# Will this change to a Trainium2 kernel pass its check?

The kernel runs 3 model parts in a row (loftr, citri, dsdec) on the 8 cores of one Trainium2 chip. It is written with Tile and Bass and kept as a source tree under src/, which a build step joins into one file. The check builds it, runs it in the instruction-level simulator with the race detector on, and compares the outputs with a reference. The source before the change passes.

## The change

~~~diff
--- a/src/citri/pool.py
+++ b/src/citri/pool.py
@@ -4,7 +4,7 @@
 from src.common.sync import wait
 from src.common.vectors import add_bias, of
 MEAN, SQUEEZE, EXCITE, ROWS = 0, 1, 3, (0, 3)
-def run(k, s):
+def run(k, s, piece):
     nc, v = k.nc, k.nc.vector
     ps = k.bank16(SQUEEZE)[:, 0:128]
     wait(v, s.pe(nc.tensor.transpose(ps, k["land_hsum"][:, :], k["ident"][:, :])))
@@ -20,10 +20,12 @@
     m = s.dve(v.scalar_tensor_tensor(k["mean16"][:, :], k["mean"][:, :], 1.0 / 1024, of(k, "citri_b_down0", 0, CHUNKS),
                                      ALU.mult, ALU.add))
     sq, ex = k.bank(SQUEEZE)[:, 0:1], k.bank(EXCITE)[:, 0:CHUNKS]
+    piece()
     wait(nc.tensor, m)
     m = chain(k, sq, [(k["w_sq"][:, c, :], k["mean16"][:, c:c + 1]) for c in range(CHUNKS)])
     wait(nc.scalar, s.pe(m))
     m = s.act(nc.scalar.activation(k["squeezed"][:, :], sq.to_broadcast([128, 128]), ACT.Relu, bias=of(k, "citri_b_sq0")))
+    piece()
     wait(nc.tensor, m)
     for c in range(CHUNKS):
         m = nc.tensor.matmul(ex[:, c:c + 1], k["w_ex"][:, 128 * c:128 * c + 128], k["squeezed"][:, 0:1], start=True, stop=True)
@@ -31,6 +33,7 @@
     m = s.dve(v.tensor_tensor(k["gate"][:, :], ex, of(k, "citri_b_ex0", 0, CHUNKS), ALU.add))
     wait(nc.scalar, m)
     m = s.act(nc.scalar.activation(k["gate"][:, :], k["gate"][:, :], ACT.Sigmoid))
+    piece()
     wait(v, m)
     return last, s.dve(v.tensor_tensor(k["gls"][:, :], k["gate"][:, :], of(k, "citri_ls0", 0, CHUNKS), ALU.mult))
 def rows(k, s):
--- a/src/dsdec/run.py
+++ b/src/dsdec/run.py
@@ -10,16 +10,14 @@
         cache.pieces(k, s, numbers, engines)
         warm.spin(k, spins, bank=cache.SPIN)
 def beside_states(k):
-    lists = cache.touched(range(4))
-    with Section(k, "cache_a", pe=lists["pe"] + " vec_rows2 b5", act=lists["act"], dve=lists["dve"] + " vecs2 b5") as s:
-        cache.pieces(k, s, range(4))
-        s.early(vectors.turn(k, s, vectors.SECOND, "vec_rows2", "vecs2", 5), "vecs2")
-        warm.spin(k, 9, bank=cache.SPIN)
+    with Section(k, "beside_states", pe="vec_rows2 ident ones b4 b5", dve="vecs2 b5") as s:
+        vectors.turn(k, s, vectors.SECOND, "vec_rows2", "vecs2", 5)
+        warm.spin(k, 8, bank=cache.SPIN)
 def turn_behind_norm(k):
-    with Section(k, "cache_b", pe="lat3 lat4 ident ones b3 b5 b6 b7", act="latT b7", dve="latT b5 b6") as s:
-        for i, engine, bank in ((7, "dve", 6), (8, "act", 7), (9, "dve", 5)):
+    with Section(k, "cache_b", pe="lat1 lat2 lat3 ident ones b3 b4 b5 b6 b7", act="latT b4 b7", dve="latT b5 b6") as s:
+        for i, engine, bank in ((3, "dve", 6), (4, "act", 7), (5, "dve", 5), (6, "act", 4)):
             cache.piece(k, s, i, engine, (), bank)
-        warm.spin(k, 3, bank=3)
+        warm.spin(k, 1, bank=3)
 def turn_uk(k):
     with Section(k, "dsdec_uk", pe="w_uk ident b6 b7", act="ukT b7", dve="ukT b6") as s:
         cache.keys_up(k, s)
@@ -29,13 +27,17 @@
 def query(k):
     with Section(k, "dsdec_query",
                  pe="ones land_hsum parts w_sq mean16 squeezed w_ex sqT ident hT1 w_qd0 w_qd1 w_kv qn ukT qnT qr "
-                    "b0 b1 b3 b4 b5 b6 b7",
-                 act="vecs2 squeezed gate xdT sqT qnT msg_q b1 b5 b6",
-                 dve="parts mean vecs2 mean16 gate gls y48 x48 xdT hT1 small qn kvs turns qc qs qr msg_q b0 b1 b3 b4 b7",
+                    "lat3 lat4 b0 b1 b2 b3 b4 b5 b6 b7",
+                 act="vecs2 squeezed gate xdT sqT qnT msg_q latT b1 b5 b6",
+                 dve="parts mean vecs2 mean16 gate gls y48 x48 xdT hT1 small qn kvs turns qc qs qr msg_q latT b0 b1 b3 b4 b5 b7",
                  pool="small half") as s:
-        last, gate = pool.run(k, s)
+        spare = iter(((7, "dve", 4), (8, "dve", 5), (9, "act", 6)))
+        def piece():
+            i, engine, bank = next(spare)
+            cache.piece(k, s, i, engine, (), bank)
+        last, gate = pool.run(k, s, piece)
         s.early(last, "w_down0 w_down1 w_down2 w_down3")
-        warm.spin(k, 6, bank=5)
+        warm.spin(k, 3, bank=2)
         absorb.run(k, s, *project.run(k, s, finish.kept(k, s, gate)))
 def wait_for_queries(k):
     lists = cache.touched(BESIDE_QUERIES)
--- a/src/loftr/keys.py
+++ b/src/loftr/keys.py
@@ -3,52 +3,61 @@
 from src.common.sync import wait
 from src.common.vectors import add_bias
 from src.loftr.config import CHUNKS, HEAD, ROWS, TAIL
-TILES = {"a": (0, ROWS), "b": (ROWS, TAIL)}
 BANKS = {"ka": 2, "kb": 3, "va": 4, "vb": 5}
+STATE = (0, 1, 6, 7)
+def groups(k, what):
+    return [(k.bank(BANKS[what])[TAIL * c:TAIL * c + TAIL, 0:128], slice(128 * c, 128 * c + 128)) for c in range(CHUNKS)]
 def project(k, s, what, ready):
-    first, rows = TILES[what[1]]
-    out, weight = k.bank(BANKS[what])[0:rows, :], k["w_" + what[0]]
+    weight = k["w_" + what[0]]
     wait(k.nc.tensor, *ready)
-    return s.pe(chain(k, out, [(k["hT"][:, c, first:first + rows], weight[:, c, :]) for c in range(CHUNKS)], start=False))
+    if what[1] == "a":
+        return s.pe(chain(k, k.bank(BANKS[what]), [(k["hT"][:, c, 0:ROWS], weight[:, c, :]) for c in range(CHUNKS)], start=False))
+    for c in range(CHUNKS):
+        for out, cols in groups(k, what):
+            m = k.nc.tensor.matmul(out, k["hT"][:, c, ROWS:ROWS + TAIL], weight[:, c, cols], start=False, stop=c == CHUNKS - 1)
+    return s.pe(m)
 def biases(k):
     for what, bank in BANKS.items():
-        rows = TILES[what[1]][1]
-        add_bias(k, k.bank(bank)[0:rows, :], "loftr_b_" + what[0], rows=rows)
+        if what[1] == "a":
+            add_bias(k, k.bank(bank), "loftr_b_" + what[0])
+        else:
+            for out, cols in groups(k, what):
+                add_bias(k, out, "loftr_b_" + what[0], rows=TAIL, cols=cols)
 def run(k, s, ready):
-    nc = k.nc
+    nc, v = k.nc, k.nc.vector
     done = {what: project(k, s, what, ready if what == "ka" else ()) for what in BANKS}
+    z = {"a": k.bank(BANKS["ka"]), "b": k.bank(BANKS["kb"])[:, 0:128]}
     low, expd, key = {}, {}, {}
-    for t, (_, rows) in TILES.items():
-        wait(nc.vector, done["k" + t])
-        low[t] = s.dve(nc.vector.tensor_scalar(k["km" + t][0:rows, :], k.bank(BANKS["k" + t])[0:rows, :], 0.0, None, ALU.min))
+    for t in "ab":
+        wait(v, done["k" + t])
+        low[t] = s.dve(v.tensor_scalar(k["km" + t][:, :], z[t], 0.0, None, ALU.min))
         wait(nc.scalar, low[t])
-        expd[t] = s.act(nc.scalar.activation(k["ke" + t][0:rows, :], k["km" + t][0:rows, :], ACT.Exp))
-    for t, (_, rows) in TILES.items():
-        wait(nc.vector, expd[t])
-        key[t] = s.dve(nc.vector.scalar_tensor_tensor(k["k" + t][0:rows, :], k.bank(BANKS["k" + t])[0:rows, :], 1.0,
-                                                      k["ke" + t][0:rows, :], ALU.add, ALU.max))
+        expd[t] = s.act(nc.scalar.activation(k["ke" + t][:, :], k["km" + t][:, :], ACT.Exp))
+    for t in "ab":
+        wait(v, expd[t])
+        key[t] = s.dve(v.scalar_tensor_tensor(k["k" + t][:, :], z[t], 1.0, k["ke" + t][:, :], ALU.add, ALU.max))
     wait(nc.scalar, done["va"])
     va = s.act(nc.scalar.copy(k["vxa"][:, :, 0:HEAD], k.bank(BANKS["va"]).rearrange("p (h e) -> p h e", e=HEAD)))
-    wait(nc.vector, done["vb"])
-    vb = s.dve(nc.vector.tensor_copy(k["vxb"][0:TAIL, :, 0:HEAD], k.bank(BANKS["vb"])[0:TAIL, :].rearrange("p (h e) -> p h e", e=HEAD)))
+    wait(v, done["vb"])
+    vb = s.dve(v.tensor_copy(k["vxb"][:, :, 0:HEAD], k.bank(BANKS["vb"])[:, 0:128].rearrange("p (h e) -> p h e", e=HEAD)))
     state(k, s, (key["a"], va), (key["b"], vb))
 def state(k, s, ready_a, ready_b):
-    nc = k.nc
-    out = [k.bank(b)[:, 0:260].rearrange("p (c n) -> p c n", c=2) for b in (0, 1)]
-    for t, ready in (("a", ready_a), ("b", ready_b)):
-        rows = TILES[t][1]
-        wait(nc.tensor, *ready)
-        for i in range(CHUNKS):
-            m = nc.tensor.matmul(out[i // 2][:, i % 2, :], k["k" + t][0:rows, 128 * i:128 * i + 128],
-                                 k["vx" + t][0:rows, 2 * i:2 * i + 2, :], start=t == "a" and i % 2 == 0,
-                                 stop=t == "b", skip_group_check=True)
-            if t == "b" and i % 2:
-                wait(nc.scalar if i == 3 else nc.vector, s.pe(m))
+    nc, out = k.nc, [k.bank(b)[:, 0:2 * (HEAD + 1)] for b in STATE]
+    wait(nc.tensor, *ready_a)
+    for i in range(CHUNKS):
+        nc.tensor.matmul(out[i], k["ka"][:, 128 * i:128 * i + 128], k["vxa"][:, 2 * i:2 * i + 2, :], start=True, stop=False)
+    wait(nc.tensor, *ready_b)
+    for i in range(CHUNKS):
+        rows = slice(TAIL * i, TAIL * i + TAIL)
+        m = nc.tensor.matmul(out[i], k["kb"][rows, :], k["vxb"][rows, :, :], start=False, stop=True)
+    m = s.pe(m)
     part = k["part"][:, :].rearrange("p (c n) -> p c n", c=CHUNKS)
-    for half in range(2):
+    wait(nc.vector, m)
+    wait(nc.scalar, m)
+    for i in (0, 2, 1, 3):
         for lo, cols in ((0, slice(0, 65)), (64, slice(65, 130))):
-            to, source = part[lo:lo + 64, 2 * half:2 * half + 2, :], out[half][lo:lo + 64, :, cols]
-            if half:
+            to, source = part[lo:lo + 64, i, :], out[i][lo:lo + 64, cols]
+            if i > 1:
                 s.act(nc.scalar.copy(to, source))
             else:
                 s.dve(nc.vector.tensor_copy(to, source))
--- a/src/loftr/norm_in.py
+++ b/src/loftr/norm_in.py
@@ -8,11 +8,12 @@
     a = norms.centre(k, s, outa, xa, k["stat_a"], root_a)
     b = norms.centre(k, s, outb, xb, k["stat_b"][0:SIDE], root_b)
     return a, b
-def turned(k, s, a, b, out, gain, bias, banks, ready_a, ready_b):
+def turned(k, s, a, b, out, gain, bias, banks, ready_a, ready_b, between=lambda: None):
     nc, marks = k.nc, []
     views = [k.bank16(bank)[:, 0:2 * TOKENS].rearrange("p (c t) -> p c t", c=2) for bank in banks]
     wait(nc.tensor, ready_a)
     turn.blocks(k, lambda c: views[c // 2][:, c % 2, 0:ROWS], a, range(4))
+    between()
     wait(nc.tensor, ready_b)
     for half, engine in enumerate((nc.vector, nc.scalar)):
         wait(engine, s.pe(turn.blocks(k, lambda c: views[half][:, c % 2, ROWS:TOKENS], b, (2 * half, 2 * half + 1), slice(0, SIDE))))
@@ -20,8 +21,8 @@
         affine = turn.affine_act if c > 1 else turn.affine_dve
         marks.append(affine(k, s, out[:, c, :], views[c // 2][:, c % 2, :], of(k, gain, c), of(k, bias, c)))
     return marks[1], marks[3]
-def first(k, s, a, b, *vectors):
+def first(k, s, a, b, vectors, between):
     for engine in (k.nc.scalar, k.nc.vector):
-        wait(engine, *vectors)
-    return turned(k, s, k["xna"], k["xnb"], k["hT"], "loftr_g_a", "loftr_b_a", (0, 1), a, b)
+        wait(engine, vectors)
+    return turned(k, s, k["xna"], k["xnb"], k["hT"], "loftr_g_a", "loftr_b_a", (0, 1), a, b, between)
 
--- a/src/loftr/plan.py
+++ b/src/loftr/plan.py
@@ -14,16 +14,16 @@
         Slot("land_state", (128, 8, LAND), BF16, w, 7392, "load", "state"),
         Slot("sx", (128, CHUNKS, 130), BF16, w, 11552, "load", "mix"),
         Slot("vxa", (128, HEADS, 65), BF16, w, 13600, "load", "keys"),
-        Slot("vxb", (128, HEADS, 65), BF16, w, 14656, "load", "keys"),
+        Slot("vxb", (128, 2, 65), BF16, w, 14656, "load", "keys"),
         Slot("ka", (128, 512), BF16, w, 15712, "keys", "keys"),
-        Slot("kb", (128, 512), BF16, w, 16736, "keys", "keys"),
+        Slot("kb", (128, 128), BF16, w, 16736, "keys", "keys"),
         Slot("mixT", (128, CHUNKS, TOKENS), BF16, w, 17760, "mix", "attn_out"),
         Slot("x2a", (128, 512), F32, w, 19136, "attn_out", "mlp"),
         Slot("x2b", (128, 512), F32, w, 21184, "attn_out", "mlp"),
         Slot("kma", (128, 512), F32, w, 23232, "keys", "keys"),
         Slot("kea", (128, 512), BF16, w, 25280, "keys", "keys"),
-        Slot("kmb", (128, 512), F32, w, 26304, "keys", "keys"),
-        Slot("keb", (128, 512), BF16, w, 28352, "keys", "keys"),
+        Slot("kmb", (128, 128), F32, w, 26304, "keys", "keys"),
+        Slot("keb", (128, 128), BF16, w, 28352, "keys", "keys"),
         Slot("qm", (128, CHUNKS, TOKENS), F32, w, 23232, "query", "query"),
         Slot("qe", (128, CHUNKS, TOKENS), BF16, w, 25984, "query", "query"),
         Slot("mixa", (128, 512), BF16, w, 23232, "mix", "mix"),
--- a/src/loftr/run.py
+++ b/src/loftr/run.py
@@ -8,26 +8,27 @@
 def front(k):
     with Section(k, "loftr_front",
                  pe="ones vec_rows tap_rows xna xnb hT ident pick bias w_k w_v ka kb vxa vxb b0 b1 b2 b3 b4 b5 b6 b7",
-                 act="primed half hT vecs kma kea kmb keb vxa part b1 b4",
-                 dve="xa xb stats statsb stat_a stat_b xna xnb vecs hT kma kmb kea keb ka kb vxb part b0 b2 b3 b5 b7",
+                 act="primed half hT vecs kma kea kmb keb vxa b1 b4 b6 b7",
+                 dve="xa xb stats statsb stat_a stat_b xna xnb vecs hT kma kmb kea keb ka kb vxb b0 b1 b2 b3 b5 b7",
                  pool="stat_a stat_b half") as s:
         warm.prime(k, s, ACT.Exp)
         warm.spin(k, 13, bank=6)
         normed = norm_in.normed(k, s, k["xa"][:, :], k["xb"][0:SIDE, :], k["xna"][:, :], k["xnb"][0:SIDE, :])
         early = vectors.turn(k, s, vectors.FIRST, "vec_rows", "vecs", 7)
+        warm.spin(k, 3, bank=6)
+        ready = norm_in.first(k, s, *normed, early, lambda: warm.spin(k, 2, bank=6))
         keys.biases(k)
         warm.spin(k, 3, bank=6)
-        ready = norm_in.first(k, s, *normed, early)
-        warm.spin(k, 2, bank=6)
-        s.early(vectors.turn(k, s, vectors.TAPS, "tap_rows", "taps", 7, early), "taps")
-        warm.spin(k, 2, bank=6)
         keys.run(k, s, ready)
+        s.early(("act", s.count["act"]), "part")
+        s.early(("dve", s.count["dve"]), "part")
+        s.early(vectors.turn(k, s, vectors.TAPS, "tap_rows", "taps", 5), "taps")
 def queries(k):
     with Section(k, "loftr_query", pe="hT w_q b2 b3", act="qm qe", dve="vecs b_q1 qm qe qT b2 b3") as s:
         query.run(k, s)
 def middle(k):
     with Section(k, "loftr_middle",
-                 pe="land_state ident sx qT mixa mixb mixT xa xb pick bias1 x2na x2nb h2T hidT xT_lo xT_hi un lat2 lat3 ones "
+                 pe="land_state ident sx qT mixa mixb mixT xa xb pick bias1 x2na x2nb h2T hidT xT_lo xT_hi un lat0 lat1 ones "
                     "b0 b1 b2 b3 b4 b5 b6 b7",
                  act="primed half sx mixT x2a x2b h2T hidT xT_hi edges cstat un hTc vecs2 latT b0 b1 b2 b3 b4 b5",
                  dve="sx inv mixa mixb mixT stats statsb stat_a stat_b x2na x2nb h2T x2a x2b ident taps diag_a xT_lo edges "
@@ -39,8 +40,10 @@
         def piece(*numbers, bank=None):
             for i in numbers:
                 pieces.append(cache.piece(k, s, i, "act", pieces[-1] if pieces else (), bank))
-        mixed = mix.run(k, s, state_in, lambda *read: (attn_out.start(k, *state_in, *read), piece(4), warm.spin(k, 2, bank=6)))
-        h2, x2 = attn_out.run(k, s, mixed, lambda: (warm.spin(k, 3, bank=6), piece(5), warm.spin(k, 3, bank=6)))
+        warm.spin(k, 4, bank=6)
+        mixed = mix.run(k, s, state_in, lambda *read: (attn_out.start(k, *state_in, *read), piece(0), warm.spin(k, 2, bank=6)))
+        h2, x2 = attn_out.run(k, s, mixed, lambda: (warm.spin(k, 3, bank=6), piece(1), warm.spin(k, 3, bank=6)))
+        warm.spin(k, 4, bank=4)
         hidden = mlp.up(k, s, h2)
         diag = taps.by_dve(k, s, 0)
         mlp.biases(k, x2)
@@ -58,7 +61,7 @@
         last = conv.convolve(k, s, 3)
         s.early(last, "diag_b")
         warm.spin(k, 3, bank=4)
-        piece(6, bank=2)
+        piece(2, bank=2)
         warm.spin(k, 3, bank=4)
         normed = conv.normed(k, s, first, last)
         s.early(normed[0], "b6 b7")
--- a/src/schedule.py
+++ b/src/schedule.py
@@ -47,15 +47,14 @@
 def first_layers(k):
     loads(k)
     loftr.front(k)
-    taps.by_pool(k, 2)
     gather(k, 0, k["land_state"][:, :, :], k["part"][:, :])
-    taps.by_pool(k, 3)
+    for c in (2, 3, 1):
+        taps.by_pool(k, c)
     k.stream.pause("land_state")
     lat = dsdec_load.cache(k)
-    k.stream.run("stream_loftr2", [lat[2], *loftr_load.weights(k, "w_mup", "w_mdown"), lat[3], lat[4]])
-    k.stream.run("stream_citri", citri_load.weights(k))
+    k.stream.run("stream_loftr2", loftr_load.weights(k, "w_mup", "w_mdown") + lat[2:4])
+    k.stream.run("stream_citri", citri_load.weights(k) + lat[4:5])
     loftr.queries(k)
-    taps.by_pool(k, 1)
     dsdec.beside_states(k)
     loftr.middle(k)
     dsdec.turn_behind_norm(k)
~~~

## Review

The diff moves cache pieces, regroups the loftr key tail into PSUM partition groups, and moves Pool taps and loads. This look asks what loftr/run.py before the change puts in each section and in which order.

~~~text
$ cat -n src/loftr/run.py | sed -n '1,80p'
1	from src.citri import conv, taps
2	from src.common import vectors, warm
3	from src.common.names import ACT
4	from src.common.sync import Section
5	from src.dsdec import cache
6	from src.loftr import attn_out, handover, keys, mix, mlp, norm_in, query, state
7	from src.loftr.config import SIDE
8	def front(k):
9	    with Section(k, "loftr_front",
10	                 pe="ones vec_rows tap_rows xna xnb hT ident pick bias w_k w_v ka kb vxa vxb b0 b1 b2 b3 b4 b5 b6 b7",
11	                 act="primed half hT vecs kma kea kmb keb vxa part b1 b4",
12	                 dve="xa xb stats statsb stat_a stat_b xna xnb vecs hT kma kmb kea keb ka kb vxb part b0 b2 b3 b5 b7",
13	                 pool="stat_a stat_b half") as s:
14	        warm.prime(k, s, ACT.Exp)
15	        warm.spin(k, 13, bank=6)
16	        normed = norm_in.normed(k, s, k["xa"][:, :], k["xb"][0:SIDE, :], k["xna"][:, :], k["xnb"][0:SIDE, :])
17	        early = vectors.turn(k, s, vectors.FIRST, "vec_rows", "vecs", 7)
18	        keys.biases(k)
19	        warm.spin(k, 3, bank=6)
20	        ready = norm_in.first(k, s, *normed, early)
21	        warm.spin(k, 2, bank=6)
22	        s.early(vectors.turn(k, s, vectors.TAPS, "tap_rows", "taps", 7, early), "taps")
23	        warm.spin(k, 2, bank=6)
24	        keys.run(k, s, ready)
25	def queries(k):
26	    with Section(k, "loftr_query", pe="hT w_q b2 b3", act="qm qe", dve="vecs b_q1 qm qe qT b2 b3") as s:
27	        query.run(k, s)
28	def middle(k):
29	    with Section(k, "loftr_middle",
30	                 pe="land_state ident sx qT mixa mixb mixT xa xb pick bias1 x2na x2nb h2T hidT xT_lo xT_hi un lat2 lat3 ones "
31	                    "b0 b1 b2 b3 b4 b5 b6 b7",
32	                 act="primed half sx mixT x2a x2b h2T hidT xT_hi edges cstat un hTc vecs2 latT b0 b1 b2 b3 b4 b5",
33	                 dve="sx inv mixa mixb mixT stats statsb stat_a stat_b x2na x2nb h2T x2a x2b ident taps diag_a xT_lo edges "
34	                     "cstats cstat un hTc vecs2 b0 b1 b2 b3 b4 b5",
35	                 pool="stat_a stat_b cstat half xT_lo xT_hi x48s") as s:
36	        state_in = state.run(k, s)
37	        warm.prime(k, s, ACT.Gelu_apprx_tanh)
38	        pieces = []
39	        def piece(*numbers, bank=None):
40	            for i in numbers:
41	                pieces.append(cache.piece(k, s, i, "act", pieces[-1] if pieces else (), bank))
42	        mixed = mix.run(k, s, state_in, lambda *read: (attn_out.start(k, *state_in, *read), piece(4), warm.spin(k, 2, bank=6)))
43	        h2, x2 = attn_out.run(k, s, mixed, lambda: (warm.spin(k, 3, bank=6), piece(5), warm.spin(k, 3, bank=6)))
44	        hidden = mlp.up(k, s, h2)
45	        diag = taps.by_dve(k, s, 0)
46	        mlp.biases(k, x2)
47	        y = {("a", 0): mlp.down(k, s, "a", 0, hidden), ("b", 0): mlp.down(k, s, "b", 0), ("a", 1): mlp.down(k, s, "a", 1)}
48	        _, low = handover.run(k, s, 0, y["a", 0], y["b", 0])
49	        y["b", 1] = mlp.down(k, s, "b", 1)
50	        s.early(("pe", s.count["pe"]), "w_o w_mup w_mdown")
51	        conv.convolve(k, s, 0, low, diag)
52	        turned, high = handover.run(k, s, 1, y["a", 1], y["b", 1])
53	        for half, ready in enumerate((low, high)):
54	            handover.kept(k, s, half, ready)
55	        first = conv.convolve(k, s, 1)
56	        s.early(first, "diag_a")
57	        conv.convolve(k, s, 2, high)
58	        last = conv.convolve(k, s, 3)
59	        s.early(last, "diag_b")
60	        warm.spin(k, 3, bank=4)
61	        piece(6, bank=2)
62	        warm.spin(k, 3, bank=4)
63	        normed = conv.normed(k, s, first, last)
64	        s.early(normed[0], "b6 b7")
65	        s.early(normed[1], "b6 b7")
66	        conv.turned(k, s, *normed)
67	        for mark in (turned, y["b", 1]):
68	            s.early(mark, "y0a y0b")
~~~

loftr/run.py showed the front order: biases before first, taps before keys.run; Section lists name slots per engine. The change puts operands and outputs at multiples of TAIL. Which values have TAIL, SIDE, ROWS and TOKENS?

~~~text
$ grep -rnE '(TAIL|SIDE|ROWS|TOKENS|HEAD|CHUNKS|HEADS)\b.*=|BIAS *=' src/loftr
src/loftr/mix.py:12:                                 k["sx"][:, c, HEAD::HEAD + 1], start=True, stop=True)
src/loftr/mix.py:40:        ps = k.bank16(bank)[:, 0:2 * TOKENS].rearrange("p (c t) -> p c t", c=2)
src/loftr/query.py:10:    out = [k.bank(b)[:, 0:2 * TOKENS].rearrange("p (c t) -> p c t", c=2) for b in (2, 3)]
src/loftr/config.py:1:ROWS, TAIL, HALO = 128, 32, 5
src/loftr/config.py:2:SIDE = TAIL + 2 * HALO
src/loftr/config.py:3:TOKENS = ROWS + SIDE
src/loftr/config.py:4:WIDTH, CHUNKS = 512, 4
src/loftr/config.py:5:HEADS, HEAD = 8, 64
src/loftr/norm_in.py:13:    views = [k.bank16(bank)[:, 0:2 * TOKENS].rearrange("p (c t) -> p c t", c=2) for bank in banks]
src/loftr/mlp.py:13:        out = k.bank(UP[i // 2])[:, 0:2 * TOKENS].rearrange("p (c t) -> p c t", c=2)
src/loftr/keys.py:12:    return s.pe(chain(k, out, [(k["hT"][:, c, first:first + rows], weight[:, c, :]) for c in range(CHUNKS)], start=False))
src/loftr/keys.py:31:    va = s.act(nc.scalar.copy(k["vxa"][:, :, 0:HEAD], k.bank(BANKS["va"]).rearrange("p (h e) -> p h e", e=HEAD)))
src/loftr/keys.py:33:    vb = s.dve(nc.vector.tensor_copy(k["vxb"][0:TAIL, :, 0:HEAD], k.bank(BANKS["vb"])[0:TAIL, :].rearrange("p (h e) -> p h e", e=HEAD)))
~~~

The grep over src/loftr listed TAIL as 32. This look asks what the pages in docs say of partition quadrants, PE tiles, start flags and accumulation groups in one bank.

~~~text
$ grep -rnE 'quadrant|tile_position|accumulation group|zero region|start=True|skip_group_check|base partition|row group' docs
(library or docs, not printed)
~~~

The page 06-advanced-details.md line 154 gives start=True its scope, the bank times the quadrants written. This look asks which slots lie beside vxb, kb, kmb and keb in loftr/plan.py, since the change shrinks those.

~~~text
$ cat -n src/loftr/plan.py | sed -n '1,60p'
1	from src.common.arena import Slot
2	from src.common.names import BF16, F32
3	from src.loftr.config import CHUNKS, HEADS, HIDDEN, LAND, TOKENS
4	def slots():
5	    w = "work"
6	    return [
7	        Slot("xa", (128, 512), BF16, w, 0, "load", "attn_out"),
8	        Slot("xb", (128, 512), BF16, w, 1024, "load", "attn_out"),
9	        Slot("xna", (128, 512), BF16, w, 2048, "norm_in", "norm_in"),
10	        Slot("xnb", (128, 512), BF16, w, 3072, "norm_in", "norm_in"),
11	        Slot("hT", (128, CHUNKS, TOKENS), BF16, w, 4096, "norm_in", "query"),
12	        Slot("qT", (128, CHUNKS, TOKENS), BF16, w, 5472, "query", "mix"),
13	        Slot("part", (128, LAND), BF16, w, 6848, "keys", "state"),
14	        Slot("land_state", (128, 8, LAND), BF16, w, 7392, "load", "state"),
15	        Slot("sx", (128, CHUNKS, 130), BF16, w, 11552, "load", "mix"),
16	        Slot("vxa", (128, HEADS, 65), BF16, w, 13600, "load", "keys"),
17	        Slot("vxb", (128, HEADS, 65), BF16, w, 14656, "load", "keys"),
18	        Slot("ka", (128, 512), BF16, w, 15712, "keys", "keys"),
19	        Slot("kb", (128, 512), BF16, w, 16736, "keys", "keys"),
20	        Slot("mixT", (128, CHUNKS, TOKENS), BF16, w, 17760, "mix", "attn_out"),
21	        Slot("x2a", (128, 512), F32, w, 19136, "attn_out", "mlp"),
22	        Slot("x2b", (128, 512), F32, w, 21184, "attn_out", "mlp"),
23	        Slot("kma", (128, 512), F32, w, 23232, "keys", "keys"),
24	        Slot("kea", (128, 512), BF16, w, 25280, "keys", "keys"),
25	        Slot("kmb", (128, 512), F32, w, 26304, "keys", "keys"),
26	        Slot("keb", (128, 512), BF16, w, 28352, "keys", "keys"),
27	        Slot("qm", (128, CHUNKS, TOKENS), F32, w, 23232, "query", "query"),
28	        Slot("qe", (128, CHUNKS, TOKENS), BF16, w, 25984, "query", "query"),
29	        Slot("mixa", (128, 512), BF16, w, 23232, "mix", "mix"),
30	        Slot("mixb", (128, 512), BF16, w, 24256, "mix", "mix"),
31	        Slot("inv", (128, 2, HEADS), F32, w, 25280, "mix", "mix"),
32	        Slot("b_q1", (128, 4), F32, w, 29376, "load", "query"),
33	        Slot("stats", (128, 12), F32, w, 29440, "norm_in", "mlp"),
34	        Slot("stat_a", (128, 2), F32, w, 29504, "norm_in", "mlp"),
35	        Slot("stat_b", (128, 2), F32, w, 29536, "norm_in", "mlp"),
36	        Slot("statsb", (128, 12), F32, w, 29568, "norm_in", "mlp"),
37	        Slot("x2na", (128, 512), BF16, w, 2048, "attn_out", "attn_out"),
38	        Slot("x2nb", (128, 512), BF16, w, 3072, "attn_out", "attn_out"),
39	        Slot("h2T", (128, CHUNKS, TOKENS), BF16, w, 4096, "attn_out", "mlp"),
40	        Slot("hidT", (128, HIDDEN, TOKENS), BF16, w, 5472, "mlp", "mlp"),
41	        Slot("y0a", (128, 512), BF16, w, 13600, "mlp", "down"),
42	        Slot("y0b", (128, 512), BF16, w, 14656, "mlp", "down"),
43	        Slot("w_q", (128, 4, 512), BF16, "wa", 0, "load", "query"),
44	        Slot("w_k", (128, 4, 512), BF16, "wa", 4096, "load", "keys"),
45	        Slot("w_v", (128, 4, 512), BF16, "wa", 8192, "load", "keys"),
46	        Slot("w_o", (128, 4, 512), BF16, "wa", 12288, "load", "attn_out"),
47	        Slot("w_mup", (128, 4, 1024), BF16, "wa", 16384, "load", "mlp"),
48	        Slot("w_mdown", (128, 8, 512), BF16, "wa", 24576, "load", "mlp"),
49	    ]
~~~

This look asks in which order schedule.py runs loads, gathers, Pool taps and sections.

~~~text
$ cat -n src/schedule.py | sed -n '1,80p'
1	from src import outputs
2	from src.citri import load as citri_load
3	from src.citri import plan as citri_plan
4	from src.citri import run as citri
5	from src.citri import taps
6	from src.common import consts, vectors
7	from src.common.exchange import follow, gather, open_links, rows_from_first, scatter
8	from src.common.stream import Stream
9	from src.dsdec import load as dsdec_load
10	from src.dsdec import plan as dsdec_plan
11	from src.dsdec import run as dsdec
12	from src.loftr import load as loftr_load
13	from src.loftr import plan as loftr_plan
14	from src.loftr import run as loftr
15	ORDER = ["load", "norm_in", "keys", "cache", "query", "taps", "state", "mix", "attn_out", "mlp", "handover", "conv", "uk", "uk_out",
16	         "up", "down", "pool", "kept", "project", "absorb", "own_gate", "fresh", "scores", "context", "citri_out", "y1_out",
17	         "mix_d", "merge", "ffn_up", "ffn_down", "end"]
18	def slots():
19	    return consts.slots() + vectors.slots() + loftr_plan.slots() + citri_plan.slots() + dsdec_plan.slots()
20	def loads(k):
21	    nc, table = k.nc, consts.tables(k.nc)
22	    consts.load_cast(k, table)
23	    k.rank = nc.partition_id()
24	    own, side = loftr_load.rows(k)
25	    k.stream.group("rows_own", nc.sync, own)
26	    k.stream.group("rows_side", nc.scalar, side)
27	    k.stream.group("vectors_early", nc.sync, vectors.rows(k, "vec_rows", vectors.EARLY))
28	    k.stream.group("bias_early", nc.scalar, vectors.bias_rows(k, "bias"))
29	    k.stream.group("taps", nc.scalar, vectors.taps(k))
30	    k.stream.run("stream_loftr", loftr_load.weights(k, "w_k", "w_v", "w_q", "w_o") + dsdec_load.cache(k)[0:2])
31	    k.stream.group("vectors_late", nc.sync, vectors.rows(k, "vec_rows2", vectors.LATE)
32	                   + vectors.bias_rows(k, "bias1", "bias2"))
33	    k.stream.group("tables", nc.sync, consts.rest(k, table) + dsdec_load.constants(k))
34	    loftr_load.fills(k)
35	def run(k):
36	    with k.tc.manual_schedule():
37	        k.stream = Stream(k)
38	        outputs.landings(k)
39	        landings = [k[n][:] for n in ("land_state", "land_hsum", "x48", "land_kept", "y48")] + [k.rows0, k.tail0]
40	        with open_links(k, landings, 6) as k.links:
41	            first_layers(k)
42	        landings = [k[n][:] for n in ("land_q", "land_k", "land_c", "land_m", "land_x", "land_h", "land_y")]
43	        with open_links(k, landings + [k.rows1], 8) as k.links:
44	            last_layer(k)
45	def flat(k, name):
46	    return k[name][:, :, :].rearrange("p c t -> p (c t)")
47	def first_layers(k):
48	    loads(k)
49	    loftr.front(k)
50	    taps.by_pool(k, 2)
51	    gather(k, 0, k["land_state"][:, :, :], k["part"][:, :])
52	    taps.by_pool(k, 3)
53	    k.stream.pause("land_state")
54	    lat = dsdec_load.cache(k)
55	    k.stream.run("stream_loftr2", [lat[2], *loftr_load.weights(k, "w_mup", "w_mdown"), lat[3], lat[4]])
56	    k.stream.run("stream_citri", citri_load.weights(k))
57	    loftr.queries(k)
58	    taps.by_pool(k, 1)
59	    dsdec.beside_states(k)
60	    loftr.middle(k)
61	    dsdec.turn_behind_norm(k)
62	    rows_from_first(k, 2, flat(k, "x48"), flat(k, "x48s"))
63	    outputs.send_y0(k, 4)
64	    for odd in range(2):
65	        k.nc.scalar.dma_start(out=k["y0p"][64 * odd:64 * odd + 64, :], in_=k["y0a"][odd::2, :])
66	    k.stream.run("stream_query", dsdec_load.early(k))
67	    citri.hidden(k)
68	    gather(k, 1, k["land_hsum"][:, :], k["msg_hsum"][:, :], "R p f -> S (R p) f")
69	    dsdec.fill(k, "hT1", "sqT", "q32", "p32")
70	    scatter(k, 3, k["land_kept"][:, :, :], k["y48s"][:, :, :])
71	    gather(k, 5, k["y48"][:, :, :], k["land_kept"][:, 0, :], last=True)
72	    k.stream.pause("y48")
73	    k.stream.run("stream_gate", dsdec_load.cache(k)[5:6] + dsdec_load.rotations(k) + citri_load.scale(k) + dsdec_load.middle(k))
74	def last_layer(k):
75	    dsdec.turn_uk(k)
76	    dsdec.query(k)
77	    dsdec.fill(k, "xs", "mixTd", "hidTd")
78	    scatter(k, 0, k["land_q"][:, :, :], k["msg_q"][:, :, :])
79	    scatter(k, 1, k["land_k"][:, :, :], k["kvs"][:, :], "R (S j) f -> S j R f")
80	    dsdec.wait_for_queries(k)
~~~

This look asks where the diag tiles and the citri weights lie and in which phases, since the Pool taps and the streams move.

~~~text
$ grep -rnE . src/citri/plan.py
1:from src.citri.config import CHUNKS, HALF, HIDDEN, KEPT, TAPS
2:from src.common.arena import Slot
3:from src.common.names import BF16, F32
4:def slots():
5:    w, c = "work", "const"
6:    halves = (128, HALF // 2, 138)
7:    out = [Slot(f"w_up{i}", (128, CHUNKS, 512), BF16, "cup", 8192 * i, "load", "up") for i in range(4)]
8:    out += [Slot(f"w_down{i}", (128, 4, 1024), BF16, "cdown", 8192 * i, "load", "pool") for i in range(4)]
9:    return out + [
10:        Slot("xT_lo", halves, BF16, w, 15712, "handover", "conv"),
11:        Slot("xT_hi", halves, BF16, w, 16288, "handover", "conv"),
12:        Slot("diag_a", (128, 2, TAPS, 256), BF16, "wa", 0, "taps", "conv"),
13:        Slot("diag_b", (128, 2, TAPS, 256), BF16, "diag", 0, "taps", "conv"),
14:        Slot("un", (128, CHUNKS, 128), BF16, w, 0, "conv", "conv"),
15:        Slot("cstats", (128, 12), F32, w, 23040, "conv", "conv"),
16:        Slot("cstat", (128, 3), F32, w, 23104, "conv", "conv"),
17:        Slot("hTc", (128, CHUNKS, 128), BF16, w, 2048, "conv", "up"),
18:        Slot("hidc", (128, HIDDEN, 128), BF16, w, 4096, "up", "down"),
19:        Slot("hsum", (128, HIDDEN), BF16, c, 2752, "up", "up"),
20:        Slot("hsum32", (128, HIDDEN), F32, c, 4192, "up", "up"),
21:        Slot("msg_hsum", (HIDDEN, 128), BF16, w, 24768, "up", "up"),
22:        Slot("land_hsum", (128, 128), BF16, c, 6432, "load", "pool"),
23:        Slot("parts", (128, 8, HIDDEN), BF16, w, 25024, "pool", "pool"),
24:        Slot("mean", (128, CHUNKS), F32, c, 2784, "pool", "pool"),
25:        Slot("yb", (128, 1024), BF16, w, 8192, "down", "citri_out"),
26:        Slot("y1", (128, 1024), BF16, w, 10240, "citri_out", "y1_out"),
27:        Slot("squeezed", (128, 128), BF16, w, 12288, "pool", "own_gate"),
28:        Slot("mean16", (128, CHUNKS), BF16, w, 12544, "pool", "pool"),
29:        Slot("y0p", (128, 512), BF16, w, 12576, "conv", "citri_out"),
30:        Slot("ls", (128, 1024), BF16, w, 16896, "down", "citri_out"),
31:        Slot("sig", (128, 1024), BF16, w, 18944, "own_gate", "citri_out"),
32:        Slot("yls", (128, 1024), BF16, w, 20992, "own_gate", "citri_out"),
33:        Slot("y48s", (128, CHUNKS, KEPT), BF16, w, 23552, "down", "down"),
34:        Slot("x48s", (128, HALF, KEPT), BF16, w, 24320, "handover", "conv"),
35:        Slot("x48", (128, HALF, KEPT), BF16, w, 29696, "load", "kept"),
36:        Slot("y48", (128, CHUNKS, KEPT), BF16, w, 30720, "load", "kept"),
37:        Slot("land_kept", (128, 8, KEPT), BF16, w, 31488, "load", "kept"),
38:        Slot("gate", (128, CHUNKS), F32, w, 24704, "pool", "kept"),
39:        Slot("gls", (128, CHUNKS), F32, w, 24736, "pool", "kept"),
40:        Slot("w_sq", (128, CHUNKS, 128), BF16, "gate", 0, "load", "pool"),
(42 lines in all)
~~~

This look asks which banks and waits attn_out.py uses, since four spins into bank 4 now follow attn_out.run in middle.

~~~text
$ grep -rnE . src/loftr/attn_out.py
1:from src.common.matmul import chain
2:from src.common.sync import wait
3:from src.common.vectors import add_bias
4:from src.loftr import norm_in
5:from src.loftr.config import CHUNKS, ROWS, SIDE
6:TILES = {"a": (0, ROWS), "b": (ROWS, SIDE)}
7:BANKS = {"a": 4, "b": 5}
8:def start(k, *ready):
9:    nc = k.nc
10:    wait(nc.tensor, *ready)
11:    for t, (_, rows) in TILES.items():
12:        out = k.bank(BANKS[t])[0:rows, :]
13:        add_bias(k, out, "loftr_b_o", rows=rows)
14:        nc.tensor.matmul(out, k["ident"][0:rows, 0:rows], k["x" + t][0:rows, :], start=False, stop=False)
15:def run(k, s, mixed, meanwhile):
16:    nc, done = k.nc, {}
17:    for t, (first, rows) in TILES.items():
18:        out = k.bank(BANKS[t])[0:rows, :]
19:        for half in range(2):
20:            wait(nc.tensor, *([mixed[half]] if t == "a" else ()))
21:            terms = [(k["mixT"][:, c, first:first + rows], k["w_o"][:, c, :]) for c in range(CHUNKS)][2 * half:2 * half + 2]
22:            m = chain(k, out, terms, start=False, stop=half == 1)
23:        done[t] = s.pe(m)
24:    a, b = norm_in.normed(k, s, k.bank(BANKS["a"]), k.bank(BANKS["b"])[0:SIDE, :], k["x2na"][:, :], k["x2nb"][0:SIDE, :],
25:                          (done["a"],), (done["b"],))
26:    meanwhile()
27:    h2 = norm_in.turned(k, s, k["x2na"], k["x2nb"], k["h2T"], "loftr_g_m", "loftr_b_m", (0, 1), a, b)
28:    for t, ready in (("a", a), ("b", b)):
29:        rows = TILES[t][1]
30:        wait(nc.scalar, ready)
31:        m = s.act(nc.scalar.copy(k["x2" + t][0:rows, :], k.bank(BANKS[t])[0:rows, :]))
32:    return h2, m
~~~

This look asks what taps.by_pool waits on and writes, since its three calls now all follow the gather.

~~~text
$ grep -rnE . src/citri/taps.py
1:from src.citri.config import HALF, TAPS
2:from src.common.names import ALU
3:from src.common.sync import Section
4:def diag(k, c):
5:    return k["diag_a" if c < 2 else "diag_b"][:, c % 2]
6:def by_pool(k, c):
7:    with Section(k, f"citri_taps{c}", pool="ident taps " + ("diag_a" if c < 2 else "diag_b")) as s:
8:        shape = [128, TAPS, 128]
9:        for h in range(2):
10:            taps = k["taps"][:, :].rearrange("p (j h c) -> p j h c", j=TAPS, h=2)[:, :, h, c:c + 1]
11:            s.pool(k.nc.gpsimd.tensor_tensor(diag(k, c)[:, :, 128 * h:128 * h + 128],
12:                                             k["ident"][:, :].unsqueeze(1).to_broadcast(shape), taps.to_broadcast(shape), ALU.mult))
13:def by_dve(k, s, c):
14:    for j in range(TAPS):
15:        for h in range(2):
16:            tap = 8 * j + HALF * h + c
17:            m = k.nc.vector.tensor_scalar(diag(k, c)[:, j, 128 * h:128 * h + 128], k["ident"][:, :], k["taps"][:, tap:tap + 1],
18:                                          None, ALU.mult)
19:    return s.dve(m)
~~~

attn_out.py lines 28-31 let ACT copy banks 4 and 5 to x2a and x2b after the PE transposes, and run returns without a PE wait. What does warm.spin write and wait on?

~~~text
$ grep -rnE . src/common/warm.py
1:def spin(k, count, bank=7):
2:    one = k["ones"][:, 0:1]
3:    for _ in range(count):
4:        k.nc.tensor.matmul(k.bank(bank), one.to_broadcast([128, 128]), one.to_broadcast([128, 512]), start=True, stop=True)
5:def prime(k, s, func):
6:    return s.act(k.nc.scalar.activation(k["primed"][:, :], k["half"][:, :], func))
~~~

This look asks where mlp.py waits for h2 and x2 and which banks it takes first.

~~~text
$ grep -rnE . src/loftr/mlp.py
1:from src.common.matmul import chain
2:from src.common.names import ACT, ALU
3:from src.common.sync import wait
4:from src.common.vectors import add_bias, of
5:from src.loftr.attn_out import TILES
6:from src.loftr.config import CHUNKS, HIDDEN, TOKENS
7:UP = (2, 3, 6, 0)
8:DOWN = {("a", 0): 1, ("b", 0): 4, ("a", 1): 5, ("b", 1): 7}
9:def up(k, s, ready):
10:    nc, marks = k.nc, []
11:    wait(nc.tensor, *ready)
12:    for i in range(HIDDEN):
13:        out = k.bank(UP[i // 2])[:, 0:2 * TOKENS].rearrange("p (c t) -> p c t", c=2)
14:        m = chain(k, out[:, i % 2, :], [(k["w_mup"][:, j, 128 * i:128 * i + 128], k["h2T"][:, j, :]) for j in range(CHUNKS)],
15:                  shared=True)
16:        if i % 2:
17:            wait(nc.scalar, s.pe(m))
18:            for h in (i - 1, i):
19:                marks.append(s.act(nc.scalar.activation(k["hidT"][:, h, :], out[:, h % 2, :], ACT.Gelu_apprx_tanh,
20:                                                        bias=of(k, "loftr_b_mup", h))))
21:    return marks
22:def biases(k, *ready):
23:    wait(k.nc.tensor, *ready)
24:    for (t, half), bank in DOWN.items():
25:        rows = TILES[t][1]
26:        add_bias(k, k.bank(bank)[0:rows, 0:256], "loftr_b_mdown", rows=rows, cols=slice(256 * half, 256 * half + 256))
27:def down(k, s, t, half, hidden=()):
28:    nc, (first, rows) = k.nc, TILES[t]
29:    out, cols = k.bank(DOWN[t, half])[0:rows, 0:256], slice(256 * half, 256 * half + 256)
30:    for i in range(HIDDEN):
31:        wait(nc.tensor, *hidden[i:i + 1])
32:        m = nc.tensor.matmul(out, k["hidT"][:, i, first:first + rows], k["w_mdown"][:, i, cols], start=False,
33:                             stop=i == HIDDEN - 1)
34:    wait(nc.vector, s.pe(m))
35:    return s.dve(nc.vector.tensor_tensor(k["y0" + t][0:rows, cols], out, k["x2" + t][0:rows, cols], ALU.add))
~~~

For the key groups this look turns to docs/trainium-docs/memories/02-psum.md.

~~~text
$ cat -n docs/trainium-docs/memories/02-psum.md | sed -n '130,200p'
(library or docs, not printed)
~~~

In 02-psum.md, lines 156, 166 and 169 treat start=True and open groups by bank and quadrant. This look asks what norm_in.py lets the PE wait on in turned, the last PE code ahead of the four bank 4 spins.

~~~text
$ cat -n src/loftr/norm_in.py | sed -n '1,30p'
1	from src.common import norms, turn
2	from src.common.sync import wait
3	from src.common.vectors import of
4	from src.loftr.config import EPS, ROWS, SIDE, TOKENS
5	def normed(k, s, xa, xb, outa, outb, ready_a=(), ready_b=()):
6	    root_a = norms.statistics(k, s, [xa], k["stats"], k["stat_a"][:, :], EPS, [ready_a])
7	    root_b = norms.statistics(k, s, [xb], k["statsb"][0:SIDE], k["stat_b"][0:SIDE, :], EPS, [ready_b])
8	    a = norms.centre(k, s, outa, xa, k["stat_a"], root_a)
9	    b = norms.centre(k, s, outb, xb, k["stat_b"][0:SIDE], root_b)
10	    return a, b
11	def turned(k, s, a, b, out, gain, bias, banks, ready_a, ready_b):
12	    nc, marks = k.nc, []
13	    views = [k.bank16(bank)[:, 0:2 * TOKENS].rearrange("p (c t) -> p c t", c=2) for bank in banks]
14	    wait(nc.tensor, ready_a)
15	    turn.blocks(k, lambda c: views[c // 2][:, c % 2, 0:ROWS], a, range(4))
16	    wait(nc.tensor, ready_b)
17	    for half, engine in enumerate((nc.vector, nc.scalar)):
18	        wait(engine, s.pe(turn.blocks(k, lambda c: views[half][:, c % 2, ROWS:TOKENS], b, (2 * half, 2 * half + 1), slice(0, SIDE))))
19	    for c in range(4):
20	        affine = turn.affine_act if c > 1 else turn.affine_dve
21	        marks.append(affine(k, s, out[:, c, :], views[c // 2][:, c % 2, :], of(k, gain, c), of(k, bias, c)))
22	    return marks[1], marks[3]
23	def first(k, s, a, b, *vectors):
24	    for engine in (k.nc.scalar, k.nc.vector):
25	        wait(engine, *vectors)
26	    return turned(k, s, k["xna"], k["xnb"], k["hT"], "loftr_g_a", "loftr_b_a", (0, 1), a, b)
~~~

norm_in.py lines 14-22 showed the PE waiting on ready_a and ready_b, and no PE wait after the last transposes. Does the check report the bank 4 spins?

## Verdict

1. The change adds warm.spin(k, 4, bank=4) in loftr/run.py middle, between attn_out.run and mlp.up.
2. attn_out.py line 7 puts sum a in bank 4; lines 28-31 let ACT copy it to x2a, behind its affines. In norm_in.turned (lines 14-22) the PE waits on a and b and issues transposes; run returns with no PE wait for the copy.
3. Before, mlp.up (banks 2, 3, 6, 0) came next, and the first PE write to bank 4 was mlp.biases, which waits for x2.
4. Now warm.py line 4 writes all of bank 4, waiting on nothing. Waits on a and b order the norm's reads. PE write and ACT read are unordered: data race, and x2a may take spin sums.
5. Keys: config.py line 1 gives TAIL 32, so groups start at 0, 32, 64, 96. 02-psum.md lines 156 and 166 keep start=True to its quadrants; state's row tiles have banks 0, 1, 6, 7. Ordering between a full-array and a row-tile matmul in one bank is open.
6. by_pool(1) writes the second half of diag_a, wa 5632-11264 (2*11*256*2 = 11264); w_q is 0-4096. How Tile orders it against w_k and w_v is open.
7. Step 4 weighs most.

Forecast: data race.

## The check

~~~text
tile_stack_loftr_citri_dsdec.py: 49 modules, 1758 lines
E   concourse.bass_interp.WorkerRaceCondition: Worker process crashed during simulation: 1 (exit code 1), 2 (exit code 1), 3 (exit code 1), 4 (exit code 1), 5 (exit code 1), 6 (exit code 1), 7 (exit code 1), 8 (exit code 1)
E   Worker 1 raised bass_rust.PsumBankConflict: PSUM bank conflict (core 0): Activation READ(bank4) and the earlier PE WRITE(bank4) both use PSUM bank 4, partitions 0-31, and nothing orders them: the earlier instruction is PE instruction #198 and engine Activation is only synchronized with PE instructions through #194. Two engines may not access one 2048-byte PSUM bank within the same 32-partition quadrant at the same time, reads included and whether or not their bytes overlap (here partitions 0-127 on PE and 0-127 on Activation): the bank is one single-ported RAM per partition and the hardware does not arbitrate. On trn2 the NEFF runs to completion and NRT reports TRAINIUM_NC_ERROR_TYPE_PSUM_COLLISION (NRT_EXEC_COMPLETED_WITH_ERR, code 1004), a colliding read can return corrupted data and a colliding Activation or DVE write is mostly dropped; measured for every pairing of a PE write, an Activation read or write and a DVE read or write in one block, clean across quadrants and across banks. Order the two with a semaphore wait, or put them on different banks. (neuron-cc's scheduler fen
E   Prior Instruction I-818 :  PE Matmult out=[dt.float32@bank4_set:[[512, 128], [1, 512]]] in=[dt.bfloat16@timed_kernel/ones_102_set:[[2, 128], [0, 512]], dt.bfloat16@timed_kernel/ones_102_set:[[2, 128], [0, 128]]] start_tensor_calc=True stop_tensor_calc=True tile_size=(128, 128) tile_position=(0, 0)  layer=timed_kernel
E   Current Instruction I-812 : ACT TensorCopy wait:S[line_dve]>=48 out=[dt.float32@timed_kernel/x2a_126_set:[[512, 128], [1, 512]]] in=[dt.float32@bank4_set:[[512, 128], [1, 512]]]  update:S[line_act]++1 layer=timed_kernel
E   Prior WRITE AP: PhysicalAccessPattern(ap=[[512, 128], [1, 512]], offset=0, dtype=dt.float32, dynamic_ap_info=None, memref='bank4', memsetref='bank4_set', shape_register=None, bass_ap=None)
E   Current READ AP: PhysicalAccessPattern(ap=[[512, 128], [1, 512]], offset=0, dtype=dt.float32, dynamic_ap_info=None, memref='bank4', memsetref='bank4_set', shape_register=None, bass_ap=None)
E   Prior Instruction Traceback:
E     File "test_sim_stack_loftr_citri_dsdec.py", line 1161, in test_tile_stack_loftr_citri_dsdec
E       _rtest()
E     File "test_sim_stack_loftr_citri_dsdec.py", line 867, in test_tile_stack_loftr_citri_dsdec
E       _ret = tile_stack_loftr_citri_dsdec_kernel(tc, ins, outs)
E     File "src/main.py:18, in tile_stack_loftr_citri_dsdec_kernel
E       schedule__run(common_kernel__Kernel(tc, ins, outs, schedule__slots(), schedule__ORDER))
E     File "src/schedule.py:41, in schedule__run
E       schedule__first_layers(k)
E     File "src/schedule.py:59, in schedule__first_layers
E       loftr_run__middle(k)
E     File "src/loftr/run.py:46, in loftr_run__middle
E       common_warm__spin(k, 4, bank=4)
E     File "src/common/warm.py:4, in common_warm__spin
E       k.nc.tensor.matmul(k.bank(bank), one.to_broadcast([128, 128]), one.to_broadcast([128, 512]), start=True, stop=True)
E   Current Instruction Traceback:
E     File "test_sim_stack_loftr_citri_dsdec.py", line 1161, in test_tile_stack_loftr_citri_dsdec
E       _rtest()
E     File "test_sim_stack_loftr_citri_dsdec.py", line 867, in test_tile_stack_loftr_citri_dsdec
E       _ret = tile_stack_loftr_citri_dsdec_kernel(tc, ins, outs)
E     File "src/main.py:18, in tile_stack_loftr_citri_dsdec_kernel
E       schedule__run(common_kernel__Kernel(tc, ins, outs, schedule__slots(), schedule__ORDER))
E     File "src/schedule.py:41, in schedule__run
E       schedule__first_layers(k)
E     File "src/schedule.py:59, in schedule__first_layers
E       loftr_run__middle(k)
E     File "src/loftr/run.py:45, in loftr_run__middle
E       h2, x2 = loftr_attn_out__run(k, s, mixed, lambda: (common_warm__spin(k, 3, bank=6), piece(1), common_warm__spin(k, 3, bank=6)))
E     File "src/loftr/attn_out.py:31, in loftr_attn_out__run
E       m = s.act(nc.scalar.copy(k["x2" + t][0:rows, :], k.bank(loftr_attn_out__BANKS[t])[0:rows, :]))
E   (The other workers' errors are in this exception's `raised`, and on stderr.)
1 failed
~~~

## Finding the cause

The check confirmed the unordered access: PE spin from loftr/run.py line 46 against the ACT copy of attn_out.py line 31 in bank 4. Bank 6 is a candidate for the spins: who reads bank 6 last in mix.py, and is that mark in mixed?

~~~text
$ cat -n src/loftr/mix.py | sed -n '36,49p'
36	            done[t, half] = s.dve(v.tensor_tensor(out, num, inv, ALU.mult))
37	    meanwhile(inverse["a"], inverse["b"])
38	    marks = []
39	    for half, bank in enumerate(TURN):
40	        ps = k.bank16(bank)[:, 0:2 * TOKENS].rearrange("p (c t) -> p c t", c=2)
41	        wait(nc.tensor, done["a", half], done["b", half])
42	        for c in range(2):
43	            cols = slice(256 * half + 128 * c, 256 * half + 128 * c + 128)
44	            nc.tensor.transpose(ps[:, c, 0:ROWS], k["mixa"][:, cols], k["ident"][:, :])
45	            m = nc.tensor.transpose(ps[:, c, ROWS:TOKENS], k["mixb"][0:SIDE, cols], k["ident"][0:SIDE, 0:SIDE])
46	        m, out = s.pe(m), k["mixT"][:, 2 * half:2 * half + 2, :]
47	        wait(nc.scalar if half else v, m)
48	        marks.append(s.act(nc.scalar.copy(out, ps)) if half else s.dve(v.tensor_copy(out, ps)))
49	    return marks
~~~

This look asks which spins the changed source holds and whether the line with bank 4 after attn_out.run occurs once.

~~~text
$ grep -rnE 'warm\.spin\(' src
src/loftr/run.py:15:        warm.spin(k, 13, bank=6)
src/loftr/run.py:18:        warm.spin(k, 3, bank=6)
src/loftr/run.py:19:        ready = norm_in.first(k, s, *normed, early, lambda: warm.spin(k, 2, bank=6))
src/loftr/run.py:21:        warm.spin(k, 3, bank=6)
src/loftr/run.py:43:        warm.spin(k, 4, bank=6)
src/loftr/run.py:44:        mixed = mix.run(k, s, state_in, lambda *read: (attn_out.start(k, *state_in, *read), piece(0), warm.spin(k, 2, bank=6)))
src/loftr/run.py:45:        h2, x2 = attn_out.run(k, s, mixed, lambda: (warm.spin(k, 3, bank=6), piece(1), warm.spin(k, 3, bank=6)))
src/loftr/run.py:46:        warm.spin(k, 4, bank=4)
src/loftr/run.py:63:        warm.spin(k, 3, bank=4)
src/loftr/run.py:65:        warm.spin(k, 3, bank=4)
src/dsdec/run.py:11:        warm.spin(k, spins, bank=cache.SPIN)
src/dsdec/run.py:15:        warm.spin(k, 8, bank=cache.SPIN)
src/dsdec/run.py:20:        warm.spin(k, 1, bank=3)
src/dsdec/run.py:40:        warm.spin(k, 3, bank=2)
src/dsdec/run.py:51:        warm.spin(k, 2, bank=cache.SPIN)
src/dsdec/run.py:60:        warm.spin(k, 2, bank=0)
src/dsdec/run.py:65:        warm.spin(k, 5, bank=0)
src/dsdec/run.py:73:        warm.spin(k, 11)
src/dsdec/run.py:77:        warm.spin(k, 13)
src/dsdec/run.py:83:        warm.spin(k, 14)
src/dsdec/run.py:87:        warm.spin(k, 13)
src/dsdec/cache.py:28:        warm.spin(k, spins, bank=SPIN)
~~~

This look asks what check.log prints of the workers and of the pair in bank 4.

~~~text
$ grep -rnE 'Worker [0-9] raised|raised bass_rust|PsumBankConflict|RaceCondition' check.log
478:E   concourse.bass_interp.WorkerRaceCondition: Worker process crashed during simulation: 1 (exit code 1), 2 (exit code 1), 3 (exit code 1), 4 (exit code 1), 5 (exit code 1), 6 (exit code 1), 7 (exit code 1), 8 (exit code 1)
479:E   Worker 1 raised bass_rust.PsumBankConflict: PSUM bank conflict (core 0): Activation READ(bank4) and the earlier PE WRITE(bank4) both use PSUM bank 4, partitions 0-31, and nothing orders them: the earlier instruction is PE instruction #198 and engine Activation is only synchronized with PE instructions through #
~~~

mix.py lines 39-49 showed DVE reading the first bank of TURN for half 0, with that mark first in the returned list, which attn_out.py line 20 makes the PE wait for. check.log prints the bank 4 pair for worker 1 (core 0) and lists all 8 workers as crashed. Does the kernel pass with these spins in bank 6?

The message names PE instruction I-818, a spin of loftr/run.py line 46, writing bank 4, and ACT instruction I-812, the copy of bank 4 to x2a in attn_out.py line 31. The ACT is synchronized with the PE through #194, and the spin is #198. After its last transposes in norm_in.turned, attn_out.run gives the PE no wait; the four added spins write bank 4 at once, while the ACT copy waits for the DVE count 48 and its place in the queue. The old order put the wait for x2 in mlp.biases ahead of the next PE write to bank 4. Line 46, new in the change, set it off. Bank 6 is free there: its DVE read in mix.py line 48 is waited for in attn_out.py line 20, and mlp.up writes it later in PE order.

~~~diff
--- a/src/loftr/run.py
+++ b/src/loftr/run.py
@@ -43,7 +43,7 @@
         warm.spin(k, 4, bank=6)
         mixed = mix.run(k, s, state_in, lambda *read: (attn_out.start(k, *state_in, *read), piece(0), warm.spin(k, 2, bank=6)))
         h2, x2 = attn_out.run(k, s, mixed, lambda: (warm.spin(k, 3, bank=6), piece(1), warm.spin(k, 3, bank=6)))
-        warm.spin(k, 4, bank=4)
+        warm.spin(k, 4, bank=6)
         hidden = mlp.up(k, s, h2)
         diag = taps.by_dve(k, s, 0)
         mlp.biases(k, x2)
~~~

The bank 4 conflict should be gone, since the four spins then touch bank 6 behind the DVE read the PE already waited for. The kernel likely passes.

~~~text
tile_stack_loftr_citri_dsdec.py: 49 modules, 1758 lines
Relative error of output 0 in the simulator: 2.714e-03
Relative error of output 1 in the simulator: 3.326e-03
Relative error of output 2 in the simulator: 4.614e-03
1 passed
~~~

## Why

The change put `warm.spin(k, 4, bank=4)` directly after `attn_out.run` in `src/loftr/run.py`. Nothing orders these PE writes against ACT's copy of bank 4 to `x2a` in `attn_out.py` line 31: after its last transposes in `norm_in.turned` the PE waits for nothing before the spins. The check raised `PsumBankConflict` on that pair: the PE write was #198, and ACT was synchronized with the PE only through #194. With bank 6 in that one line and the rest of the change kept, the check passed, so the runs isolate this cause.

To carry away: in these runs, spins into bank 4 between `attn_out.run` and the wait for `x2` in `mlp.biases` failed, while the source before the change and the version that passed, whose next PE write to bank 4 follows that wait, held.

Read before the verdict: src/loftr/run.py:1-80, src/loftr/plan.py:1-60, src/schedule.py:1-80, docs/trainium-docs/memories/02-psum.md:130-200, src/loftr/norm_in.py:1-30.
